# Will this change to a Trainium2 kernel pass its check?

The kernel runs 3 model parts in a row (fnetl, yuan, dsdec) on the 8 cores of one Trainium2 chip. It is written with Tile and Bass and kept as a source tree under src/, which a build step joins into one file. The check builds it, runs it in the instruction-level simulator with the race detector on, and compares the outputs with a reference. The source before the change passes.

## The change

~~~diff
--- a/src/dsdec/stage_ffn.py
+++ b/src/dsdec/stage_ffn.py
@@ -17,12 +17,7 @@
         pe.hold(nc.vector, pe.tick(ins))
         scaled = small_norm.scaled(kit, s, x4, "dsdec_g_m")
         dve.hold(nc.scalar, scaled)
-        known, rate = small_norm.rate(kit, x4, a.bank(5, B))
         dve.hold(nc.tensor, scaled)
-        nc.scalar.preload_act_table(ACTF.Silu)
-        act.hold(nc.vector, known)
-        dve.tick(nc.vector.tensor_copy(a["X4"][:], x4))
-        pe.hold(nc.sync)
         gates, ups = ([a.bank(bank, 3 * B).rearrange("p (m t) -> p m t", m=3) for bank in banks] for banks in ((1, 6), (2, 7)))
         tail, full = FT[5][1], []
         for m, (first, count) in enumerate(FT):
@@ -31,6 +26,12 @@
             for k in range(KD):
                 for out, name in outs:
                     ins = nc.tensor.matmul(out, a[name][:, k, first : first + count], a["H3T"][:, k, :], start=k == 0, stop=k == KD - 1)
+            if m == 0:
+                known, rate = small_norm.rate(kit, x4, a.bank(5, B))
+                nc.scalar.preload_act_table(ACTF.Silu)
+                act.hold(nc.vector, known)
+                dve.tick(nc.vector.tensor_copy(a["X4"][:], x4))
+                pe.hold(nc.sync)
             if m % 3 == 2:
                 full.append(pe.tick(ins))
         dve.chain()
--- a/src/dsdec/stage_queries.py
+++ b/src/dsdec/stage_queries.py
@@ -8,14 +8,15 @@
     with kit.section("dsdec_queries") as s:
         x3, h = a["X3T"][:], a["H3T"]
         scaled = small_norm.scaled(kit, s, x3, "dsdec_g_a")
-        known, rate = small_norm.rate(kit, x3, a.bank(7, B))
-        known_rows, rate_rows = small_norm.rate_of_rows(kit, a.bank(6, 1, rows=B))
         dve.hold(nc.tensor, scaled)
         heads = a.bank(0, 4 * B).rearrange("p (j t) -> p j t", j=4)
         for j, (first, count) in enumerate(((0, 128), (192, 128), (128, 64), (320, 64))):
             for k in range(KD):
                 w = a["WQ3"][:, k, first : first + count]
                 ins = nc.tensor.matmul(heads[:count, j, :], w, h[:, k, :], start=k == 0, stop=k == KD - 1)
+            if j == 0:
+                known, rate = small_norm.rate(kit, x3, a.bank(7, B))
+                known_rows, rate_rows = small_norm.rate_of_rows(kit, a.bank(6, 1, rows=B))
         pe.hold(nc.vector, pe.tick(ins))
         act.hold(nc.vector, known)
         nc.vector.tensor_tensor(a["QB"][:, 0:2, :], heads[:, 0:2, :], norm.over(rate, 2), MULT)
~~~

## Review

The change moves small_norm.rate behind the first matmul group in two stages. What do the lines of the unchanged stage_ffn.py show about the order of holds, ticks and PSUM banks?

~~~text
$ cat -n src/dsdec/stage_ffn.py | sed -n '1,80p'
1	from concourse import mybir
2	from src.common import norm
3	from src.common.layout import cols, zero_tail
4	from src.dsdec import small_norm
5	from src.dsdec.config import B, FT, KD
6	ACTF, MULT = mybir.ActivationFunctionType, mybir.AluOpType.mult
7	def run(kit):
8	    nc, a, pe, act, dve = kit.nc, kit.arena, kit.pe, kit.act, kit.dve
9	    with kit.section("dsdec_ffn") as s:
10	        ident, total = a["CB"][:, :128], a.bank(0, KD * B)
11	        nc.tensor.matmul(total, ident, a["X3T"][:], start=True, stop=False)
12	        kit.warm(s, 4, 4)
13	        dve.tick(zero_tail(nc.vector, a["HID3"]))
14	        for r in range(8):
15	            ins = nc.tensor.matmul(total, ident, a["GO"][:, r, :], start=False, stop=r == 7)
16	        x4 = total.rearrange("p (m t) -> p m t", m=KD)
17	        pe.hold(nc.vector, pe.tick(ins))
18	        scaled = small_norm.scaled(kit, s, x4, "dsdec_g_m")
19	        dve.hold(nc.scalar, scaled)
20	        known, rate = small_norm.rate(kit, x4, a.bank(5, B))
21	        dve.hold(nc.tensor, scaled)
22	        nc.scalar.preload_act_table(ACTF.Silu)
23	        act.hold(nc.vector, known)
24	        dve.tick(nc.vector.tensor_copy(a["X4"][:], x4))
25	        pe.hold(nc.sync)
26	        gates, ups = ([a.bank(bank, 3 * B).rearrange("p (m t) -> p m t", m=3) for bank in banks] for banks in ((1, 6), (2, 7)))
27	        tail, full = FT[5][1], []
28	        for m, (first, count) in enumerate(FT):
29	            at = 64 if count == tail else 0
30	            outs = (gates[m // 3][:count, m % 3, :], "WG3"), (ups[m // 3][at : at + count, m % 3, :], "WU3")
31	            for k in range(KD):
32	                for out, name in outs:
33	                    ins = nc.tensor.matmul(out, a[name][:, k, first : first + count], a["H3T"][:, k, :], start=k == 0, stop=k == KD - 1)
34	            if m % 3 == 2:
35	                full.append(pe.tick(ins))
36	        dve.chain()
37	        for half, rows, at, m in ((0, 128, 0, slice(0, 3)), (1, 128, 0, slice(0, 2)), (1, tail, 64, slice(2, 3))):
38	            pe.hold(nc.vector, full[half])
39	            blocks, count = slice(m.start + 3 * half, m.stop + 3 * half), m.stop - m.start
40	            gate, up, gated = a["GT3"][:rows, 0, blocks, :], a["GT3"][:rows, 1, blocks, :], a["SG3"][:rows, blocks, :]
41	            over = norm.over(rate[:rows], count)
42	            dve.hold(nc.scalar, dve.tick(nc.vector.tensor_tensor(gate, gates[half][:rows, m, :], over, MULT)))
43	            dve.tick(nc.vector.tensor_tensor(up, ups[half][at : at + rows, m, :], over, MULT))
44	            act.hold(nc.vector, act.tick(nc.scalar.activation(gated, gate, ACTF.Silu)))
45	            dve.chain()
46	            made = dve.tick(nc.vector.tensor_tensor(a["HID3"][:rows, blocks, :], gated, up, MULT))
47	        s.ends(pe, a["H3T"])
48	        dve.hold(nc.tensor, made)
49	        for part in range(2):
50	            out = a.bank(3 + part, KD // 2 * B).rearrange("p (m t) -> p m t", m=KD // 2)
51	            for m in range(KD // 2):
52	                for k in range(len(FT)):
53	                    w = a["WDN"][:, k, cols(KD // 2 * part + m)]
54	                    ins = nc.tensor.matmul(out[:, m, :], w, a["HID3"][:, k, :], start=k == 0, stop=k == len(FT) - 1)
55	            line, engine = (act, nc.scalar) if part else (dve, nc.vector)
56	            copy = nc.scalar.copy if part else nc.vector.tensor_copy
57	            pe.hold(engine, pe.tick(ins))
58	            line.tick(copy(a[f"FS{part}"][:], out))
59	            s.ends(line, a[f"FS{part}"])
60	        s.last()
61	        s.ends(pe, *a.get("X3T", "GO", "CB", "SQ3", "ONES_B", "WG3", "WU3", "HID3", "WDN"))
62	        s.ends(act, *a.get("SQ3", "LNR", "EPS", "SG3", "GT3"))
63	        s.ends(dve, *a.get("X4", "H3T", "LNR", "VECB", "SG3", "GT3", "HID3"))
64	        s.ends_all(pe, act, dve)
~~~

The lines show that stage_ffn.py line 17 holds the vector engine for total, line 20 runs the rate before the FT loop, and line 25 holds nc.sync on pe with no count named. What do scaled, rate and rate_of_rows issue, and on which counters?

~~~text
$ cat -n src/dsdec/small_norm.py | sed -n '1,70p'
1	from concourse import mybir
2	from src.common import norm
3	from src.common.constants import vec
4	from src.dsdec.config import B, D, KD
5	ACTF, ALU = mybir.ActivationFunctionType, mybir.AluOpType
6	def scaled(kit, s, src, gain):
7	    nc, a, dve = kit.nc, kit.arena, kit.dve
8	    return dve.tick(nc.vector.tensor_tensor(a["H3T"][:], src, norm.along(vec(kit, gain), B), ALU.mult))
9	def rate(kit, src, total):
10	    nc, a, pe, act = kit.nc, kit.arena, kit.pe, kit.act
11	    act.hold(nc.tensor, act.tick(nc.scalar.activation(a["SQ3"][:], src, ACTF.Square)))
12	    pe.hold(nc.scalar, pe.tick(norm.column_sum(kit, total, a["SQ3"][:])))
13	    return norm.inverse_rms(kit, total, B, D)
14	def rate_of_rows(kit, total):
15	    nc, a, pe, act = kit.nc, kit.arena, kit.pe, kit.act
16	    for m in range(KD):
17	        ins = nc.tensor.matmul(total, a["SQ3"][:, m, :], a["ONES_B"][:, 0:1], start=m == 0, stop=m == KD - 1)
18	    pe.hold(nc.scalar, pe.tick(ins))
19	    log, out = a["STAT"][:B, 52:53], a["STAT"][:B, 53:54]
20	    act.tick(nc.scalar.activation(log, total, ACTF.Ln, bias=a["EPS"][:B], scale=1.0 / D))
21	    act.chain()
22	    return act.tick(nc.scalar.activation(out, log, ACTF.Exp, scale=-0.5)), out
~~~

The small_norm.py lines show act ticks and holds on nc.tensor at line 11, pe ticks at lines 12 and 18, and the tiles SQ3 and STAT. Which files define section, warm, hold, tick, chain, ends and bank?

~~~text
$ grep -rnE 'def (section|warm|hold|tick|chain|ends|ends_all|last|bank|get|column_sum|inverse_rms|over|along|wait|zero_tail|run)\b' src
src/schedule.py:21:def run(tc, ins, outs):
src/common/norm.py:4:def over(ap, blocks):
src/common/norm.py:6:def along(ap, tokens):
src/common/norm.py:8:def column_sum(kit, total, src, *, first=True, last=True):
src/common/norm.py:13:def inverse_rms(kit, total, tokens, width, rows=128):
src/common/section.py:13:    def ends(self, line, *tensors):
src/common/section.py:15:    def ends_all(self, *lines):
src/common/section.py:20:    def last(self):
src/common/kit.py:18:    def section(self, name):
src/common/kit.py:20:    def warm(self, s, bank, microseconds):
src/common/arena.py:28:    def get(self, *names):
src/common/arena.py:30:    def bank(self, i, cols, *, rows=128, at=0, dtype=mybir.dt.float32):
src/common/lines.py:6:    def tick(self, instruction):
src/common/lines.py:10:    def hold(self, engine, count=None):
src/common/lines.py:12:    def chain(self):
src/common/stream.py:47:    def hold(self, engine, *keys):
src/common/layout.py:9:def zero_tail(engine, t):
src/fnetl/stage_rows.py:8:def run(kit, rank):
src/fnetl/stage_ffn.py:75:def run(kit):
src/fnetl/stage_norm.py:7:def run(kit):
src/dsdec/stage_enter.py:2:def run(kit):
src/dsdec/stage_out.py:4:def run(kit):
src/dsdec/stage_ffn.py:7:def run(kit):
src/dsdec/stage_finish.py:4:def run(kit):
src/dsdec/stage_attend.py:93:def run(kit):
src/dsdec/stage_queries.py:6:def run(kit):
src/yuan/stage_ffn.py:7:def run(kit):
src/yuan/stage_attention.py:5:def run(kit):
src/yuan/enter.py:7:def run(kit, s, written, total):
src/yuan/stage_finish.py:5:def run(kit, part):
src/yuan/stage_norm.py:7:def run(kit):
src/yuan/attend.py:75:def run(kit, s):
~~~

The grep places hold and tick in src/common/lines.py. What exactly do hold without a count and tick emit in lines.py?

~~~text
$ cat -n src/common/lines.py | sed -n '1,40p'
1	class Line:
2	    def __init__(self, tc, engine, name):
3	        self.engine = engine
4	        self.sem = tc.alloc_semaphore(f"line_{name}")
5	        self.n = 0
6	    def tick(self, instruction):
7	        instruction.then_inc(self.sem, 1)
8	        self.n += 1
9	        return self.n
10	    def hold(self, engine, count=None):
11	        engine.wait_ge(self.sem, self.n if count is None else count)
12	    def chain(self):
13	        self.engine.wait_ge(self.sem, self.n)
~~~

The grep showed ends, ends_all and last in section.py lines 13 to 20. What do those methods record?

~~~text
$ cat -n src/common/section.py | sed -n '1,60p'
1	class Section:
2	    def __init__(self, kit, name):
3	        self.kit, self.done = kit, {}
4	        self.guard = kit.tc.tile_critical(name=name, done=self.done)
5	    def __enter__(self):
6	        for line in self.kit.lines:
7	            line.n = 0
8	        self.kit.arena.touched.clear()
9	        self.kit.arena.used.clear()
10	        self.kit.stream.enter(self)
11	        self.guard.__enter__()
12	        return self
13	    def ends(self, line, *tensors):
14	        self.at(line.sem, line.n, tensors)
15	    def ends_all(self, *lines):
16	        for line in lines:
17	            self.ends(line, *(self.kit.arena.banks[i] for i in sorted(self.kit.arena.touched)))
18	    def at(self, sem, value, tensors):
19	        self.done.setdefault((sem, value), []).extend(t[:] for t in tensors)
20	    def last(self):
21	        for line in self.kit.lines:
22	            if line.n:
23	                line.chain()
24	                line.tick(line.engine.nop())
25	                self.at(line.sem, line.n, ())
26	    def __exit__(self, *exc):
27	        listed = {t.name for tensors in self.done.values() for t in tensors}
28	        missing = {name for name in self.kit.arena.used if self.kit.arena.placed[name].name not in listed}
29	        assert exc[0] or not missing, f"done= leaves out {sorted(missing)}: the section would drain"
30	        for line in self.kit.lines:
31	            assert exc[0] or not line.n or (line.sem, line.n) in self.done, "last() is missing"
32	        return self.guard.__exit__(*exc)
~~~

The grep showed run at schedule.py line 21. In which order do the stages stand, and what is set up before them?

~~~text
$ cat -n src/schedule.py | sed -n '1,80p'
1	from concourse import mybir
2	from src.common.exchange import gather, scatter, scatter_rows, scatter_tokens, to_root
3	from src.common.kit import Kit
4	from src.dsdec import config as dsdec_config
5	from src.dsdec import loads as dsdec_loads
6	from src.dsdec import stage_attend, stage_cache, stage_enter, stage_out, stage_queries
7	from src.dsdec import stage_ffn as dsdec_ffn
8	from src.dsdec import stage_finish as dsdec_finish
9	from src.fnetl import config as fnetl_config
10	from src.fnetl import loads as fnetl_loads
11	from src.fnetl import stage_ffn, stage_norm, stage_rows
12	from src.yuan import config as yuan_config
13	from src.yuan import loads as yuan_loads
14	from src.yuan import prepare, stage_attention, stage_finish
15	from src.yuan import stage_ffn as yuan_ffn
16	from src.yuan import stage_norm as yuan_norm
17	def spec():
18	    return {**fnetl_config.SPEC, **yuan_config.SPEC, **dsdec_config.SPEC}
19	def flat(t):
20	    return t[:].rearrange("p m t -> p (m t)")
21	def run(tc, ins, outs):
22	    kit = Kit(tc, ins, outs)
23	    kit.stream.plan(fnetl_loads.plan(kit), yuan_loads.plan(kit), dsdec_loads.plan(kit))
24	    fnetl(kit)
25	    yuan(kit)
26	    dsdec(kit)
27	    assert not kit.stream.pending, kit.stream.pending[0].key
28	def gather_halves(kit, name, *more):
29	    kit.exchange.send(*(gather(flat(kit.arena[f"{name}{part}"]), kit.arena[f"IN{part}"][:]) for part in range(2)), *more)
30	def scatter_parts(kit):
31	    kit.exchange.send(*(scatter(kit.arena[f"OUT{part}"][:], kit.arena[f"IN{part}"][:]) for part in range(2)))
32	def store(kit, out, rows):
33	    for _ in kit.exchange.on_root([mybir.EngineType.SP]):
34	        kit.nc.sync.dma_start(out, rows, max_dma_last_dim=2048)
35	def fnetl(kit):
36	    stage_rows.run(kit, kit.nc.scalar.partition_id())
37	    gather_halves(kit, "X1B")
38	    stage_ffn.run(kit)
39	    scatter_parts(kit)
40	    stage_norm.run(kit)
41	def yuan(kit):
42	    a, send = kit.arena, kit.exchange.send
43	    send(gather(flat(a["ZN"]), a["GZ"][:]), to_root(a["Y0R"][:80, :], a["Y0G"][:], lambda r: a["Y0G"][:, r, :]))
44	    prepare.turn_angles(kit, 0)
45	    prepare.zero_short_block(kit)
46	    stage_attention.run(kit)
47	    store(kit, kit.outs[0][:, :].rearrange("(r p) f -> p r f", r=8), a["Y0G"][:])
48	    scatter_parts(kit)
49	    yuan_norm.run(kit)
50	    gather_halves(kit, "H2T", gather(a["LNR"][:, 80:120], a["RATE"][:]))
51	    yuan_ffn.run(kit)
52	    last_rows = [gather(a["P24"][:, part].rearrange("p m t -> p (m t)"), a[f"GX{part}"][:]) for part in range(2)]
53	    rows = [scatter(a[f"OUT{part}"][:], a[f"IN{part}"][:]) for part in range(2)]
54	    send(*last_rows, *rows)
55	def dsdec(kit):
56	    nc, a, send = kit.nc, kit.arena, kit.exchange.send
57	    stage_cache.prepare_weights(kit)
58	    stage_cache.turn_sequence(kit, 1)
59	    stage_cache.turn_sequence(kit, 2)
60	    stage_enter.run(kit)
61	    stage_queries.run(kit)
62	    send(scatter_tokens(a["QS"][:], a["GQ"][:]))
63	    stage_finish.run(kit, 0)
64	    stage_attend.run(kit)
65	    send(*(scatter_rows(a["CTX"][32 * b : 32 * b + 16, :], a["GC"][8 * b : 8 * b + 8]) for b in range(3)))
66	    stage_finish.run(kit, 1)
67	    stage_out.run(kit)
68	    y1 = nc.dram_tensor("y1_rows", [2, 320, 1024], mybir.dt.bfloat16)
69	    rows = [to_root(a[f"Y1R{h}"][:40, :], y1[h], lambda r, h=h: y1[h, 40 * r : 40 * r + 40, :]) for h in range(2)]
70	    send(gather(flat(a["OS"]), a["GO"][:]), *rows)
71	    dsdec_ffn.run(kit)
72	    send(*(to_root(flat(a[f"FS{part}"]), a[f"IN{part}"][:], lambda r, part=part: a[f"IN{part}"][:, r, 0:192]) for part in range(2)))
73	    store(kit, kit.outs[1][:, :].rearrange("r (h f) -> h r f", h=2), y1[:, :, :])
74	    dsdec_finish.run(kit)
75	    for part in range(2):
76	        cols = slice(1024 * part, 1024 * part + 1024)
77	        nc.sync.dma_start(kit.outs[2][:, cols], a[f"Y2R{part}"][:24, :])
~~~

The lines show that hold waits for line.n at the point of emission, so counts follow program order, and that Section hands done to tile_critical and calls stream.enter. How does stream.py place loads?

~~~text
$ cat -n src/common/stream.py | sed -n '1,80p'
1	from collections import namedtuple
2	RING = 12
3	Load = namedtuple("Load", "key target dst src")
4	Ticket = namedtuple("Ticket", "section sem value")
5	def kilobytes(load):
6	    return load.dst.free_nbytes() / 1024
7	class Stream:
8	    def __init__(self, tc):
9	        self.nc = tc.nc
10	        self.sems = [tc.alloc_semaphore(f"stream_{i}") for i in range(RING)]
11	        self.counts = [0] * RING
12	        self.turn = 0
13	        self.section = None
14	        self.pending, self.tickets = [], {}
15	        self.side, self.side_count = tc.alloc_semaphore("stream_side"), 0
16	    def enter(self, section):
17	        self.section, self.counts, self.side_count = section, [0] * RING, 0
18	    def plan(self, *lists):
19	        for loads in lists:
20	            self.pending += loads
21	    def feed(self, size=None, *, until=None, after=None):
22	        if after:
23	            after[0].hold(self.nc.sync, after[1])
24	        if until:
25	            size = sum(map(kilobytes, self.pending[: 1 + max(i for i, x in enumerate(self.pending) if x.key == until)]))
26	        while self.pending and size >= kilobytes(self.pending[0]) - 0.01:
27	            load = self.pending.pop(0)
28	            size -= kilobytes(load)
29	            self.start(load)
30	    def aside(self, engine, loads):
31	        for load in loads:
32	            engine.dma_start(load.dst, load.src).then_inc(self.side, 16)
33	        self.side_count += 16 * len(loads)
34	        for load in loads:
35	            self.section.at(self.side, self.side_count, (load.target,))
36	            self.tickets[load.key] = [Ticket(self.section, self.side, self.side_count)]
37	    def start(self, load):
38	        engine = self.nc.sync
39	        i = self.turn % RING
40	        self.turn += 1
41	        if self.counts[i]:
42	            engine.wait_ge(self.sems[i], self.counts[i])
43	        engine.dma_start(load.dst, load.src).then_inc(self.sems[i], 16)
44	        self.counts[i] += 16
45	        self.section.at(self.sems[i], self.counts[i], (load.target,))
46	        self.tickets.setdefault(load.key, []).append(Ticket(self.section, self.sems[i], self.counts[i]))
47	    def hold(self, engine, *keys):
48	        for ticket in (t for key in keys for t in self.tickets[key]):
49	            if ticket.section is self.section:
50	                engine.wait_ge(ticket.sem, ticket.value)
~~~

stream.py shows loads issued by start on nc.sync with tickets per section. schedule.py line 60 puts stage_enter just ahead of stage_queries. Which banks and tiles does stage_enter leave in use, and which counters end them?

~~~text
$ cat -n src/dsdec/stage_enter.py | sed -n '1,40p'
1	from src.dsdec.config import KD
2	def run(kit):
3	    nc, a, pe, act, dve = kit.nc, kit.arena, kit.pe, kit.act, kit.dve
4	    with kit.section("dsdec_enter") as s:
5	        half = KD // 2
6	        for part in range(2):
7	            total = a.bank(part, 192)
8	            for r in range(8):
9	                ins = nc.tensor.matmul(total, a["CB"][:, :128], a[f"GX{part}"][:, r, :], start=r == 0, stop=r == 7)
10	            line, engine = (act, nc.scalar) if part else (dve, nc.vector)
11	            copy = nc.scalar.copy if part else nc.vector.tensor_copy
12	            pe.hold(engine, pe.tick(ins))
13	            s.ends(pe, a[f"GX{part}"])
14	            x = a["X3T"][:, half * part : half * part + half, :]
15	            line.tick(copy(x, total.rearrange("p (m t) -> p m t", m=half)))
16	            s.ends(line, a["X3T"])
17	        kit.stream.feed(32.5, after=(pe, pe.n))
18	        s.last()
19	        s.ends(pe, a["CB"])
20	        s.ends_all(pe, act, dve)
~~~

schedule.py line 67 puts stage_out ahead of the dsdec ffn. Which engines read banks 1 and 2 there, and where do the marks for those banks stand?

~~~text
$ cat -n src/dsdec/stage_out.py | sed -n '1,60p'
1	from concourse import mybir
2	from src.common.layout import cols
3	from src.dsdec.config import B, KC, KD
4	def run(kit):
5	    nc, a, pe, act, dve = kit.nc, kit.arena, kit.pe, kit.act, kit.dve
6	    with kit.section("dsdec_out") as s:
7	        turned = a.bank(2, 2 * KC * B, dtype=mybir.dt.bfloat16).rearrange("p (h k t) -> p h k t", h=2, k=KC)
8	        for head in range(2):
9	            for k in range(KC):
10	                ins = nc.tensor.transpose(turned[:, head, k, :], a["GC"][:, head, cols(k)], a["CB"][:B, :B])
11	        pe.hold(nc.vector, pe.tick(ins))
12	        dve.hold(nc.tensor, dve.tick(nc.vector.tensor_copy(a["GCT"][:], turned)))
13	        mixed = a.bank(0, 2 * B).rearrange("p (h t) -> p h t", h=2)
14	        for head in range(2):
15	            for k in range(KC):
16	                latents = a["GCT"][:, head, k, :].rearrange("p (b r) -> p r b", b=3)
17	                w = a["WUV"][:, k, 128 * head : 128 * head + 128]
18	                ins = nc.tensor.matmul(mixed[:, head, :], w, latents, start=k == 0, stop=k == KC - 1)
19	        pe.hold(nc.vector, pe.tick(ins))
20	        dve.hold(nc.tensor, dve.tick(nc.vector.tensor_copy(a["MX3"][:], mixed)))
21	        out = a.bank(1, KD * B).rearrange("p (m t) -> p m t", m=KD)
22	        for m in range(KD):
23	            for head in range(2):
24	                ins = nc.tensor.matmul(out[:, m, :], a["WO3"][:, head, cols(m)], a["MX3"][:, head, :], start=head == 0, stop=head == 1)
25	        pe.hold(nc.scalar, pe.tick(ins))
26	        act.tick(nc.scalar.copy(a["OS"][:], out))
27	        s.ends(act, a["OS"])
28	        s.last()
29	        s.ends(pe, *a.get("CB", "GC", "GCT", "WUV", "WO3", "MX3"))
30	        s.ends(dve, *a.get("GCT", "MX3"))
31	        s.ends_all(pe, act, dve)
~~~

stage_out.py line 12 reads bank 2 on dve and line 26 reads bank 1 on act; line 31 ends the touched banks on pe, act and dve alike. Where are the loads fed, and can one follow the SP hold?

~~~text
$ grep -rnE 'feed\(|aside\(|stream\.hold' src
src/common/stream.py:21:    def feed(self, size=None, *, until=None, after=None):
src/common/stream.py:30:    def aside(self, engine, loads):
src/common/constants.py:42:    kit.stream.aside(engine, loads + extra)
src/common/constants.py:44:    nc, dve, a, hold = kit.nc, kit.dve, kit.arena, kit.stream.hold
src/common/constants.py:53:    kit.stream.hold(nc.vector, "TABF")
src/common/constants.py:55:    kit.stream.hold(nc.tensor, "VECR")
src/fnetl/stage_rows.py:14:        kit.stream.feed(until="WD1")
src/fnetl/stage_ffn.py:83:        kit.stream.feed(until="WO", after=(pe, 3))
src/fnetl/dft.py:7:    nc, a, pe, act, dve, hold = kit.nc, kit.arena, kit.pe, kit.act, kit.dve, kit.stream.hold
src/fnetl/stage_norm.py:15:        kit.stream.feed(16, after=(pe, full[1]))
src/dsdec/stage_enter.py:17:        kit.stream.feed(32.5, after=(pe, pe.n))
src/dsdec/stage_attend.py:99:        kit.stream.feed(until="WD3", after=(pe, pe.n))
src/yuan/stage_ffn.py:30:                kit.stream.feed(until="WO3", after=(pe, pe.tick(ins)))
src/yuan/stage_ffn.py:51:        kit.stream.feed(10.8, after=(pe, full))
src/yuan/stage_ffn.py:74:        kit.stream.hold(nc.tensor, "WDN")
src/yuan/stage_attention.py:10:        kit.stream.feed(until="WU", after=(pe, 2))
src/yuan/prepare.py:16:                kit.stream.hold(nc.scalar, place)
~~~

stage_enter.py line 17 calls feed with a size of 32.5 kilobytes. What is dsdec/loads.py's order of loads?

~~~text
$ cat -n src/dsdec/loads.py | sed -n '1,60p'
1	from src.common import layout
2	from src.common.stream import Load
3	from src.dsdec.config import HID, KC, MINE, TILES
4	def cache(kit):
5	    a, ins, out = kit.arena, kit.ins, []
6	    for b in range(MINE):
7	        whole = ins["dsdec_lat_past"][b].rearrange("(p t) c -> p t c", t=TILES)
8	        out += [Load("LAT", a["LAT"], a["LAT"][:, b, t : t + 4], whole[:, t : t + 4]) for t in (0, 4)]
9	    rot = ins["dsdec_rot_past"][:, :, :].rearrange("b (p t) c -> p b t c", t=TILES)
10	    return out + [Load("ROT", a["ROT"], a["ROT"][:], rot)]
11	def angles(kit):
12	    t, out = kit.arena["TURN3"], []
13	    for c, name in enumerate(("dsdec_cos", "dsdec_sin")):
14	        out += [Load("TURN3", t, t[32 * h : 32 * h + 32, c : c + 1], kit.ins[name][:, :].rearrange("o e -> e o")) for h in range(2)]
15	    return out
16	def latent(kit, place, name):
17	    return Load(place, kit.arena[place], kit.arena[place][:], kit.ins[name][:, :, :].rearrange("(k p) h e -> p k (h e)", k=KC))
18	def plan(kit):
19	    a, ins, out = kit.arena, kit.ins, angles(kit) + cache(kit)
20	    out += [latent(kit, "WUK", "dsdec_w_uk"), latent(kit, "WUV", "dsdec_w_uv")]
21	    out += layout.load(kit, "WQ3", "dsdec_w_q") + layout.load(kit, "WKV", "dsdec_w_kv")
22	    out.append(Load("GCR", a["GCR"], a["GCR"][:, :], ins["dsdec_g_c"][:].unsqueeze(0).to_broadcast([3, 512])))
23	    src = ins["dsdec_w_o"]
24	    out += [Load("WO3", a["WO3"], a["WO3"][:, h, :], src[128 * h : 128 * h + 128, :]) for h in range(2)]
25	    gate, up = layout.load(kit, "WG3", "dsdec_w_gate", 4), layout.load(kit, "WU3", "dsdec_w_up", 4)
26	    for pair in zip(gate, up):
27	        out += pair
28	    wd, src = a["WDN"], ins["dsdec_w_down"]
29	    out += [Load("WD3", wd, wd[:, k, :], src[128 * k : 128 * k + 128, :]) for k in range(5)]
30	    return out + [Load("WD3", wd, wd[: HID - 640, 5, :], src[640:HID, :])]
~~~

dsdec/loads.py lines 21 and 25 build WQ3, WKV, WG3 and WU3 with layout.load. stage_enter.py line 17 and stage_attend.py line 99 hold the last feeds before the ffn. For the early reads of WG3, WU3 and WQ3, what do the feeds and holds of yuan/stage_ffn.py show?

~~~text
$ cat -n src/yuan/stage_ffn.py | sed -n '5,84p'
5	SILU, MULT = mybir.ActivationFunctionType.Silu, mybir.AluOpType.mult
6	BANKS = ((0, 1), (2, 3), (4, 5), (6, 7))
7	def run(kit):
8	    nc, a, pe, act, dve, pool = kit.nc, kit.arena, kit.pe, kit.act, kit.dve, kit.pool
9	    with kit.section("yuan_ffn") as s:
10	        parts = [a[f"IN{part}"][:].rearrange("p r (k t) -> p r k t", k=KD // 2) for part in range(2)]
11	        made = []
12	        pool.tick(zero_tail(nc.gpsimd, a["HID"]))
13	        kit.warm(s, 7, 6)
14	        def outputs(m):
15	            count, up_from = FT[m][1], 64 if FT[m][1] <= 64 else 0
16	            gate, up = (a.bank(bank, T) for bank in BANKS[m % 4])
17	            return gate[:count, :], up[up_from : up_from + count, :]
18	        def products(m, part):
19	            first, count = FT[m]
20	            for k in range(KD // 2):
21	                for out, name in zip(outputs(m), ("WG", "WU")):
22	                    ins = nc.tensor.matmul(
23	                        out, a[name][:, KD // 2 * part + k, first : first + count], parts[part][:, :, k, :],
24	                        start=part == 0 and k == 0, stop=part == 1 and k == KD // 2 - 1,
25	                    )
26	            return ins
27	        for m in range(4):
28	            ins = products(m, 0)
29	            if m == 0:
30	                kit.stream.feed(until="WO3", after=(pe, pe.tick(ins)))
31	        for m, (first, count) in enumerate(FT):
32	            if m >= 4:
33	                dve.hold(nc.tensor, made[m - 4])
34	                products(m, 0)
35	            full = pe.tick(products(m, 1))
36	            (gate, up), scaled, gated = outputs(m), a["GT"][:count, m % 2], a["SG"][:count, m % 2, :]
37	            pe.hold(nc.vector, full)
38	            rate = a["RATE"][:count].rearrange("p r t -> p (r t)")
39	            over = dve.tick(nc.vector.tensor_tensor(scaled[:, 0, :], gate, rate, MULT))
40	            dve.tick(nc.vector.tensor_tensor(scaled[:, 1, :], up, rate, MULT))
41	            dve.hold(nc.scalar, over)
42	            act.hold(nc.vector, act.tick(nc.scalar.activation(gated, scaled[:, 0, :], SILU)))
43	            dve.chain()
44	            if m == len(FT) - 1:
45	                pool.hold(nc.vector)
46	                nc.vector.tensor_tensor(a["HID"][64 : 64 + count, m, :], gated, scaled[:, 1, :], MULT)
47	            made.append(dve.tick(nc.vector.tensor_tensor(a["HID"][:count, m, :], gated, scaled[:, 1, :], MULT)))
48	        s.ends(act, a["GT"])
49	        s.ends(dve, *a.get("GT", "RATE"))
50	        s.ends(pe, *a.get("IN0", "IN1", "WG", "WU"))
51	        kit.stream.feed(10.8, after=(pe, full))
52	        nc.scalar.preload_act_table_set(norm.TABLES)
53	        def product(blocks, outs):
54	            for m, out in zip(blocks, outs):
55	                for k in range(len(FT) - 1):
56	                    if m == 0:
57	                        dve.hold(nc.tensor, made[k])
58	                    nc.tensor.matmul(out, a["WDN"][:, k, cols(m)], a["HID"][:, k, :], start=k == 0, stop=False)
59	            if blocks[0] == 0:
60	                dve.hold(nc.tensor, made[-1])
61	            for half, m, out in zip((slice(0, 64), slice(64, 128)), blocks, outs):
62	                nc.tensor.matmul(out, a["WDN"][half, len(FT) - 1, cols(m)], a["HID"][half, len(FT) - 1, :], start=False, stop=False)
63	            return [
64	                nc.tensor.matmul(out[:, T - 24 :], a["CB"][:, :128], a["XM"][:, m, :], start=False, stop=True)
65	                for m, out in zip(blocks, outs)
66	            ]
67	        def last_rows(part):
68	            act.hold(nc.vector)
69	            dve.chain()
70	            late = a[f"OUT{part}"][:, 7, :].rearrange("p (m t) -> p m t", m=8)[:, :, LATE:]
71	            dve.tick(nc.vector.tensor_copy(a["P24"][:, part], late))
72	            s.ends(dve, a["P24"])
73	        dve.hold(nc.tensor, made[2])
74	        kit.stream.hold(nc.tensor, "WDN")
75	        evacuate.by_receiver(kit, s, KD, (4, 5, 6, 7, 0, 1, 2, 3), product, per_part=8, tokens=ROWS, after_part=last_rows)
76	        s.last()
77	        s.ends(pool, a["HID"])
78	        s.ends(pe, *a.get("HID", "WDN", "XM", "CB"))
79	        s.ends(act, a["SG"])
80	        s.ends(dve, *a.get("SG", "HID"))
81	        s.ends_all(pe, act, dve)
~~~

Does the changed kernel keep every hazard closed in the simulator?

## Verdict

1. The change puts the first matmul group ahead of the rate on PE, in stage_queries.py and stage_ffn.py.
2. Before, PE also waited for the Square (small_norm.py line 11) ahead of that group. Now dve.hold(scaled) stands there; it covers H3T, the operand written inside the section.
3. Banks: the queries' first group and rates use 0, 7 and 6; the ffn's first group uses 1 and 2, then the rate uses 5. The x4 sum stays in bank 0, which no later ffn line writes, and the holds on scaled and known still order Square and the X4 copy. The group at index 0 stops before the column sum starts.
4. Earlier users: stage_out reads bank 1 on act and bank 2 on dve, stage_enter bank 0 on dve. Their ends_all lines list these in the done that Section hands to tile_critical.
5. Weights: WG3 and WU3 are fed in yuan/stage_ffn.py line 51 and stage_enter.py line 17, WQ3 by line 30, ahead of the SP hold.
6. Counts: ffn pe ticks stay in the order GO, sum, then the two of full; SP still waits for the sum. Query ticks stay sum 1, rows 2, heads 3. Act and dve orders stay.
7. The weightiest risk is a deadlock: the column sum on PE and, in the ffn, SP's hold now stand behind a group that reads loaded weights. Those loads precede the hold, so no cycle appears. It likely passes.

Forecast: passes.

## The check

~~~text
tile_stack_fnetl_yuan_dsdec.py: 41 modules, 1817 lines
Relative error of output 0 in the simulator: 2.731e-03
Relative error of output 1 in the simulator: 6.372e-03
Relative error of output 2 in the simulator: 7.368e-03
1 passed
~~~

## What the pass rests on

The check passed, so the changed order is safe in the simulator, and the printed lines do not show why. In the changed stage_ffn.py the PE hold on scaled is the wait that stands between the DVE write of H3T and the early group. Does the kernel fail once that wait is gone?

dve.hold(nc.tensor, scaled) in dsdec/stage_ffn.py makes PE wait until DVE has written H3T through small_norm.scaled. Before the change, the Square's hold in small_norm.rate also covered it, since ACT waited for scaled first. The group at m equal to 0 now runs ahead of that hold, and Tile adds no wait between instructions of one section. Without the wait, PE may read H3T right after the GO sum and nothing orders that read after DVE's write, so the race detector should report a data race on H3T.

~~~diff
--- a/src/dsdec/stage_ffn.py
+++ b/src/dsdec/stage_ffn.py
@@ -17,7 +17,6 @@
         pe.hold(nc.vector, pe.tick(ins))
         scaled = small_norm.scaled(kit, s, x4, "dsdec_g_m")
         dve.hold(nc.scalar, scaled)
-        dve.hold(nc.tensor, scaled)
         gates, ups = ([a.bank(bank, 3 * B).rearrange("p (m t) -> p m t", m=3) for bank in banks] for banks in ((1, 6), (2, 7)))
         tail, full = FT[5][1], []
         for m, (first, count) in enumerate(FT):
~~~

The run should stop with a RaceCondition on H3T in the dsdec_ffn section, between the vector engine's tensor_tensor from small_norm.py line 8 and the PE matmul of the first group.

~~~text
tile_stack_fnetl_yuan_dsdec.py: 41 modules, 1816 lines
E   concourse.bass_interp.WorkerRaceCondition: Worker process crashed during simulation: 1 (exit code 1), 2 (exit code 1), 3 (exit code 1), 4 (exit code 1), 5 (exit code 1), 6 (exit code 1), 7 (exit code 1), 8 (exit code 1)
E   Worker 1 raised bass_rust.RaceCondition: Single-core race (core 0)
E   WRITE(timed_kernel/H3T_2678) without proper synchronization with prior op READ(timed_kernel/H3T_2678) which is PE instruction #1633, but this WRITE is only synchronized with PE instructions through #1631.
E   Prior Instruction I-3541 :  PE Matmult wait:S[stream_5]>=96 out=[dt.float32@bank2_set:[[512, 128], [1, 24]]] in=[dt.bfloat16@timed_kernel/H3T_2678_set:[[384, 128], [1, 24]], dt.bfloat16@timed_kernel/WU3_118_set:[[10944, 128], [1, 128]]] start_tensor_calc=True stop_tensor_calc=False tile_size=(128, 128) tile_position=(0, 0)  layer=timed_kernel
E   Current Instruction I-3538 : DVE TensorTensor wait:S[DMAHOSTGEN0_88]>=112 out=[dt.bfloat16@timed_kernel/H3T_2678_set:[[384, 128], [1, 384]]] in=[dt.float32@bank0_set:[[512, 128], [1, 384]], dt.bfloat16@timed_kernel/VECB_250_set+92:[[108, 128], [1, 16], [0, 24]]] op=AluOpType.mult  update:S[line_dve]++1 layer=timed_kernel
E   Prior READ AP: PhysicalAccessPattern(ap=[[384, 128], [1, 24]], offset=0, dtype=dt.bfloat16, dynamic_ap_info=None, memref='timed_kernel/H3T_2678', memsetref='timed_kernel/H3T_2678_set', shape_register=None, bass_ap=None)
E   Current WRITE AP: PhysicalAccessPattern(ap=[[384, 128], [1, 384]], offset=0, dtype=dt.bfloat16, dynamic_ap_info=None, memref='timed_kernel/H3T_2678', memsetref='timed_kernel/H3T_2678_set', shape_register=None, bass_ap=None)
E   Shadow view of prior READ:1491
E   Shadow view of current WRITE:1489
E   Prior Instruction Traceback:
E     File "test_sim_stack_fnetl_yuan_dsdec.py", line 1161, in test_tile_stack_fnetl_yuan_dsdec
E       _rtest()
E     File "test_sim_stack_fnetl_yuan_dsdec.py", line 867, in test_tile_stack_fnetl_yuan_dsdec
E       _ret = tile_stack_fnetl_yuan_dsdec_kernel(tc, ins, outs)
E     File "src/main.py:5, in tile_stack_fnetl_yuan_dsdec_kernel
E       schedule__run(tc, ins, outs)
E     File "src/schedule.py:26, in schedule__run
E       schedule__dsdec(kit)
E     File "src/schedule.py:71, in schedule__dsdec
E       dsdec_stage_ffn__run(kit)
E     File "src/dsdec/stage_ffn.py:27, in dsdec_stage_ffn__run
E       ins = nc.tensor.matmul(out, a[name][:, k, first : first + count], a["H3T"][:, k, :], start=k == 0, stop=k == dsdec_config__KD - 1)
E   Current Instruction Traceback:
E     File "test_sim_stack_fnetl_yuan_dsdec.py", line 1161, in test_tile_stack_fnetl_yuan_dsdec
E       _rtest()
E     File "test_sim_stack_fnetl_yuan_dsdec.py", line 867, in test_tile_stack_fnetl_yuan_dsdec
E       _ret = tile_stack_fnetl_yuan_dsdec_kernel(tc, ins, outs)
E     File "src/main.py:5, in tile_stack_fnetl_yuan_dsdec_kernel
E       schedule__run(tc, ins, outs)
E     File "src/schedule.py:26, in schedule__run
E       schedule__dsdec(kit)
E     File "src/schedule.py:71, in schedule__dsdec
E       dsdec_stage_ffn__run(kit)
E     File "src/dsdec/stage_ffn.py:18, in dsdec_stage_ffn__run
E       scaled = dsdec_small_norm__scaled(kit, s, x4, "dsdec_g_m")
E     File "src/dsdec/small_norm.py:8, in dsdec_small_norm__scaled
E       return dve.tick(nc.vector.tensor_tensor(a["H3T"][:], src, common_norm__along(common_constants__vec(kit, gain), dsdec_config__B), dsdec_small_norm__ALU.mult))
E   caused by RuntimeError: in instruction I-3538: OpDebugInfo(OpDebugInfoData { op_name: None, tensorizer_id: None, filename: Some("tile_stack_fnetl_yuan_dsdec.py"), lineno: Some(804), bass_funcname: Some("dsdec_small_norm__scaled"), kernel_name: Some("test_tile_stack_fnetl_yuan_dsdec:timed_kernel"), 
E   (The other workers' errors are in this exception's `raised`, and on stderr.)
1 failed
~~~

## Why

In src/dsdec/stage_ffn.py the change lets PE read H3T in the first FT group before the Square's hold from small_norm.rate. dve.hold(nc.tensor, scaled) still stands ahead of that group, so PE waits on line_dve until DVE has written H3T. With that line removed from the changed kernel, the check reported a RaceCondition: DVE's TensorTensor write of H3T was not ordered with a PE Matmult read of H3T and WU3 into bank 2. The runs do not isolate the same hold in stage_queries.py, the bank choice or the nc.sync hold; the pass covers them together.

To carry away: in the dsdec ffn, both versions that passed held PE for scaled ahead of the first FT matmul, and the changed order without that hold raced on H3T.

Read before the verdict: src/dsdec/stage_ffn.py:1-80, src/dsdec/small_norm.py:1-70, src/common/lines.py:1-40, src/common/section.py:1-60, src/schedule.py:1-80, src/common/stream.py:1-80, src/dsdec/stage_enter.py:1-40, src/dsdec/stage_out.py:1-60, src/dsdec/loads.py:1-60, src/yuan/stage_ffn.py:5-84.
